# Will this change to a Trainium2 kernel pass its check?

The kernel runs 3 model parts in a row (opt350, modernb, gemma1b) on the 8 cores of one Trainium2 chip. It is written with Tile and Bass and kept as a source tree under src/, which a build step joins into one file. The check builds it, runs it in the instruction-level simulator with the race detector on, and compares the outputs with a reference. The source before the change passes.

## The change

~~~diff
--- a/src/common/consts.py
+++ b/src/common/consts.py
@@ -11,15 +11,15 @@
         self.select(self.causal[:], [[-1, P]], 0, 1, ALU.is_ge, MASKED)
         self.ones = self.arena.small.tile([P, P], BF16, name="ones", bufs=1)
         self.nc.gpsimd.memset(self.ones[:], 1.0)
-        self.row_pick = self.make("row_pick", [6, 6, 64], [[-1, 6], [0, 64]])
+        self.first_row, self.rest_rows = self.make("first_row", [3, 64], [[0, 64]]), self.make("rest_rows", [3, 64], [[0, 64]], 1.0, 0.0)
         for eps in (1e-5, 1e-6):
             self.arena.const(eps)
     def select(self, ap, pattern, base, mult, op, fill):
         self.nc.gpsimd.affine_select(out=ap, in_=ap, pattern=pattern, compare_op=op, fill=fill, base=base, channel_multiplier=mult)
-    def make(self, name, shape, pattern, base=0, mult=1):
+    def make(self, name, shape, pattern, other=0.0, here=1.0):
         t = self.arena.small.tile(list(shape), BF16, name=name, bufs=1)
-        self.nc.gpsimd.memset(t[:], 0.0)
-        self.select(t[:], pattern, base, mult, ALU.not_equal, 1.0)
+        self.nc.gpsimd.memset(t[:], other)
+        self.select(t[:], pattern, 0, 1, ALU.not_equal, here)
         return t
     def core_number(self):
         self.pid = self.nc.sync.partition_id()
--- a/src/common/stream.py
+++ b/src/common/stream.py
@@ -21,9 +21,10 @@
         ctx, sem = self.ctx, self.ring[self.n % RING]
         self.n += 1
         engine = engine or ctx.nc.sync
-        size = sum(columns(out) for out, _ in transfers) * transfers[0][0].shape[0] * 2
-        self.done = self.arrival[name] = max(self.done, ctx.nc.busy["tensor"] + 2.0) + max(size / RATE, ISSUE * len(transfers))
-        with ctx.tc.tile_critical(name=f"load_{name}", done={(sem, 16 * len(transfers)): [ctx.arena(name)[:]]}):
+        size = sum(columns(out) * out.shape[0] for out, _ in transfers) * 2
+        self.done = max(self.done, ctx.nc.busy["tensor"] + 2.0) + max(size / RATE, ISSUE * len(transfers))
+        self.arrival |= dict.fromkeys(name.split(), self.done)
+        with ctx.tc.tile_critical(name=f"load_{name.split()[0]}", done={(sem, 16 * len(transfers)): [ctx.arena(n)[:] for n in name.split()]}):
             if after is not None:
                 section = ctx.tc.active_crit_inst
                 info = mybir.DependencyInfo(mybir.DependencyClass.Sync, mybir.DependencyReason.DATA)
--- a/src/common/tiled.py
+++ b/src/common/tiled.py
@@ -1,6 +1,5 @@
 from src.common.base import ALU, BF16, F32, P
 from src.common.norms import rsqrt
-from src.common.pe import copy
 class Rows:
     def __init__(self, m, D, ranges=None):
         self.m, self.D, self.ranges = m, D, ranges or P // m
@@ -17,10 +16,6 @@
         for j in range(rows.ranges):
             lhsT, rhs = step(j)
             nc.tensor.matmul(out=out[rows.part(j)], lhsT=lhsT, rhs=rhs, start=first and i == 0, stop=last and i == n - 1, tile_position=(0, rows.m * j), skip_group_check=resume)
-def spread_row(ctx, rows, name, step):
-    ps = ctx.arena.bank([P, rows.width])
-    accumulate_tiled(ctx.nc, rows, ps, [step])
-    copy(ctx, ctx.arena(name)[:], ps[:])
 def row_stats(ctx, pieces, m, eps, out):
     nc, A = ctx.nc, ctx.arena
     stats = A.work("t_stats", [P, nc.vector.BN_STATS_DIM], F32)
--- a/src/gemma1b/load.py
+++ b/src/gemma1b/load.py
@@ -25,25 +25,23 @@
     ]:
         ctx.stream.later(name, make)
 def load_vectors(ctx):
-    nc, A, ins = ctx.nc, ctx.arena, ctx.ins
-    row = lambda name: ins[f"gemma1b_{name}"][:].rearrange("(o c) -> o c", o=1)
-    ctx.stream.load("g_gain_rows", [(A("g_gain_rows")[i : i + 1], row(name)) for i, name in enumerate(GAINS)])
+    nc, A, parts = ctx.nc, ctx.arena, []
+    for i, name in enumerate(GAINS):
+        raw, row = A(f"g_raw{i}"), ctx.ins[f"gemma1b_{name}"][:].rearrange("(o c) -> o c", o=1)
+        nc.real.gpsimd.memset(raw[:, 256:], 0.0)
+        parts += [(raw[32 * j : 32 * j + 32, :width], row[:, at : at + width].to_broadcast([32, width])) for j, (at, width) in enumerate(SPLIT)]
+    ctx.stream.load(" ".join(f"g_raw{i}" for i in range(len(GAINS))), parts)
     ctx.g = {"columns": Columns(ctx, [f"gemma1b_{n}" for n in ("g_qn", "g_kn", "cos", "sin")], rows="g_vectors")}
     mean = ctx.g["mean"] = A.small.tile([P, P], F32, name="g_mean", bufs=1)
     nc.real.gpsimd.memset(mean[:], 1 / 256)
+def gains(ctx):
+    for i, name in enumerate(GAINS):
+        t = ctx.g[name] = ctx.arena.small.tile([P, WIDE], F32, name=f"g_{name}", bufs=1)
+        ctx.nc.real.gpsimd.tensor_scalar(out=t[:], in0=ctx.arena(f"g_raw{i}")[:], scalar1=1.0, scalar2=None, op0=ALU.add)
+    yield FREE
 def constants(ctx):
-    yield ctx.stream.need("g_gain_rows", "g_vectors")
-    nc, A, small, raw = ctx.nc, ctx.arena, ctx.g, ctx.arena("g_gain_rows")
-    for i, name in enumerate(GAINS):
-        ps = A.bank([P, WIDE])
-        for j, (at, width) in enumerate(SPLIT):
-            nc.tensor.matmul(out=ps[32 * j : 32 * j + 32, :width], lhsT=ctx.consts.row_pick[:4, i, :32], rhs=raw[:, at : at + width], start=True, stop=True, tile_position=(0, 32 * j))
-        small[name] = A.small.tile([P, WIDE], F32, name=f"g_{name}", bufs=1)
-        nc.vector.memset(small[name][:, 256:], 0.0)
-        yield FREE
-        for rows, cols in ((slice(0, 128), slice(0, 256)), (slice(0, 32), slice(256, 384))):
-            nc.vector.tensor_scalar(out=small[name][rows, cols], in0=ps[rows, cols], scalar1=1.0, scalar2=None, op0=ALU.add)
-        yield FREE
+    yield ctx.stream.need("g_vectors")
+    nc, A, small = ctx.nc, ctx.arena, ctx.g
     small["columns"].turn()
     nq, cols = HEADS * SEQ, small["columns"]
     gain = small["qk_gain"] = A.small.tile([P, 2, nq + SEQ], F32, name="g_qk_gain", bufs=1)
--- a/src/gemma1b/plan.py
+++ b/src/gemma1b/plan.py
@@ -16,7 +16,7 @@
     Buf("g_wup", (128, KC, FH), BF16, "g_load_d", "g_up", over="g_kT"),
     *(Buf(f"g_wdown{i}", (FC, 4, D), BF16, born, "g_down") for i, born in enumerate(("g_load_w", "g_load_d"))),
     Buf("g_vectors", (6, 128), BF16, "o_load", "g_tables"),
-    Buf("g_gain_rows", (4, D), BF16, "o_load", "g_tables"),
+    *(Buf(f"g_raw{i}", (128, WIDE), BF16, "o_load", "g_gains") for i in range(4)),
     Buf("g_p", (128, 1152), BF16, "g_scores", "g_mix"),
     Buf("g_x", (128, WIDE), BF16, "g_in", "g_proj"),
     Buf("g_x4", (128, WIDE), F32, "g_proj", "g_out"),
--- a/src/opt350/finish.py
+++ b/src/opt350/finish.py
@@ -1,14 +1,14 @@
 from src.common.base import ALU, BF16
 from src.common.tiled import accumulate_tiled, row_stats
 from src.opt350.config import BLOCKS, D, EPS, T
-from src.opt350.load import row_step, spread
+from src.opt350.load import row_step
 STORE = 96
 def finish(ctx, b):
     nc, A, consts, rows, i = ctx.nc, ctx.arena, ctx.consts, b.rows, b.i
     partR, x1, y = A(f"o_partR{i}"), A(f"o_x1{i}"), A(f"o_y{i}")
     ps = A.bank([128, rows.width])
     held = i == 1 and A.hold(ps)
-    steps = [lambda j: (consts.ident[:, rows.part(j)], x1[:]), row_step(ctx, b, "b_down")]
+    steps = [lambda j: (consts.ident[:, rows.part(j)], x1[:]), row_step(ctx, b, consts.rest_rows)]
     steps += [lambda j, g=g: (consts.group[:, g, : b.own], partR[:, g, rows.cols(j)]) for g in range(b.groups)]
     accumulate_tiled(nc, rows, ps, steps)
     yield
@@ -18,9 +18,6 @@
     nc.vector.scalar_tensor_tensor(out=ps[:], in0=ps[:], scalar=mean, in1=A(f"o_g_m{i}")[:], op0=ALU.subtract, op1=ALU.mult)
     nc.vector.scalar_tensor_tensor(out=y[:], in0=ps[:], scalar=rstd, in1=A(f"o_b_m{i}")[:], op0=ALU.mult, op1=ALU.add)
     held and A.free(held)
-    yield
-def gains(ctx, b):
-    spread(ctx, b, "g_m", "b_m")
     yield
 def send_y0(ctx):
     parts = []
--- a/src/opt350/load.py
+++ b/src/opt350/load.py
@@ -1,11 +1,10 @@
 from concourse import bass
 from src.common.base import P
-from src.common.lanes import FREE
 from src.common.stream import matrix
-from src.common.tiled import spread_row
 from src.common.vectors import Columns
 from src.opt350.config import TT
-ROWS = ("b_o", "b_down", "g_a", "b_a", "g_m", "b_m")
+ROWS = ("b_o", "b_down", "b_a")
+GAINS = ("g_a", "g_m", "b_m")
 COLUMNS = ("b_q", "b_k", "b_up", "g_a", "b_a")
 def load_x(ctx):
     nc, A, ins = ctx.nc, ctx.arena, ctx.ins
@@ -38,13 +37,15 @@
     A, ins, load = ctx.arena, ctx.ins, ctx.stream.load
     load("o_wup", matrix(A("o_wup")[:].rearrange("p k m c -> p k (m c)"), ins["opt350_w_up"][:, :]))
     load("o_wdown", matrix(A("o_wdown")[:], ins["opt350_w_down"][:, :]))
-def row_step(ctx, b, name):
-    pick, rows = ctx.consts.row_pick[: len(ROWS), ROWS.index(name), : b.own], ctx.arena("o_rows")
-    return lambda j: (pick, rows[:, b.rows.cols(j)])
-def early_gains(ctx, b):
-    spread(ctx, b, "g_a", "b_a")
-    yield FREE
-def spread(ctx, b, *names):
-    for name in names:
-        spread_row(ctx, b.rows, f"o_{name}{b.i}", row_step(ctx, b, name))
+def load_gains(ctx, b):
+    rows, parts = b.rows, []
+    for name in GAINS:
+        vector = ctx.ins[f"opt350_{name}"]
+        for j in range(rows.ranges):
+            src = vector[rows.cols(j)].rearrange("(o c) -> o c", o=1).to_broadcast([b.own, rows.width])
+            parts.append((ctx.arena(f"o_{name}{b.i}")[rows.part(j)], src))
+    ctx.stream.load(" ".join(f"o_{name}{b.i}" for name in GAINS), parts)
+def row_step(ctx, b, pick):
+    rows = ctx.arena("o_rows")
+    return lambda j: (pick[:, : b.own], rows[:, b.rows.cols(j)])
 
--- a/src/opt350/plan.py
+++ b/src/opt350/plan.py
@@ -26,7 +26,7 @@
     Buf("o_wo", (128, KC, D), BF16, "o_load", "o_proj1"),
     Buf("o_wup", (128, KC, FM, 128), BF16, "o_load", "o_ffn1"),
     Buf("o_wdown", (128, FM, D), BF16, "o_load", "o_ffn1"),
-    Buf("o_rows", (6, D), BF16, "o_load", "o_sum1"),
+    Buf("o_rows", (3, D), BF16, "o_load", "o_sum1"),
 ]
 for b in BLOCKS:
     i, w = b.i, b.rows.width
@@ -37,15 +37,13 @@
         Buf(f"o_x1Tg{i}", (128, KC, b.own), BF16, f"o_proj{i}", f"o_proj{i}"),
         Buf(f"o_x1T{i}", (128, KC, b.own), BF16, f"o_proj{i}", f"o_gather{i}"),
         *(Buf(name, (128, 8, piece.stop - piece.start, b.own), BF16, "o_qkv0", f"o_ffn{i}") for name, piece in b.pieces.items()),
-        Buf(f"o_x1g{i}", (128, w), BF16, f"o_gather{i}", f"o_gather{i}"),
         Buf(f"o_x1{i}", (128, w), BF16, f"o_gather{i}", f"o_sum{i}"),
         *(Buf(f"o_hT{i}{m}", (128, b.n), BF16, f"o_ffn{i}", f"o_ffn{i}") for m in range(FM)),
         *(Buf(f"o_part{i}{g}", (128, D), BF16, f"o_ffn{i}", f"o_ffn{i}", over=" ".join(b.pieces), at=2 * D * g) for g in range(b.groups)),
         Buf(f"o_partR{i}", (128, b.groups, D), BF16, "o_qkv0", f"o_sum{i}"),
         Buf(f"o_y{i}", (128, w), BF16, f"o_ffn{i}", "m_proj1"),
-        Buf(f"o_g_a{i}", (128, w), BF16, f"gains{i}", f"o_gather{i}"),
-        Buf(f"o_b_a{i}", (128, w), BF16, f"gains{i}", f"o_gather{i}"),
-        Buf(f"o_g_m{i}", (128, w), BF16, f"gainsm{i}", f"o_sum{i}"),
-        Buf(f"o_b_m{i}", (128, w), BF16, f"gainsm{i}", f"o_sum{i}"),
+        Buf(f"o_g_a{i}", (128, w), BF16, "o_load", f"o_gather{i}"),
+        Buf(f"o_g_m{i}", (128, w), BF16, "o_load", f"o_sum{i}"),
+        Buf(f"o_b_m{i}", (128, w), BF16, "o_load", f"o_sum{i}"),
     ]
 
--- a/src/opt350/proj.py
+++ b/src/opt350/proj.py
@@ -14,7 +14,7 @@
     wo, mixR, x = A("o_wo"), A(f"o_mixR{i}"), A(f"o_xown{i}")
     y = A.bank([128, rows.width])
     held = b.i == 1 and A.hold(y)
-    steps = [lambda j: (consts.ident[:, rows.part(j)], x[:]), row_step(ctx, b, "b_o")]
+    steps = [lambda j: (consts.ident[:, rows.part(j)], x[:]), row_step(ctx, b, consts.first_row)]
     steps += [lambda j, r=r: (mixR[:, r], wo[:, r, rows.cols(j)]) for r in range(KC)]
     accumulate_tiled(nc, rows, y, steps)
     A.traced.add(f"projected{i}")
@@ -42,8 +42,6 @@
     keep_x1(ctx, b)
     yield SENT
 def keep_x1(ctx, b):
-    real, A, i = ctx.nc.real, ctx.arena, b.i
-    t, hat = A(f"o_x1g{i}"), A(f"o_hat{i}")
-    real.gpsimd.tensor_tensor(out=t[:], in0=hat[:], in1=A(f"o_g_a{i}")[:], op=ALU.mult)
-    real.gpsimd.tensor_tensor(out=A(f"o_x1{i}")[:], in0=t[:], in1=A(f"o_b_a{i}")[:], op=ALU.add)
+    A, i = ctx.arena, b.i
+    ctx.nc.real.gpsimd.tensor_tensor(out=A(f"o_x1{i}")[:], in0=A(f"o_hat{i}")[:], in1=A(f"o_g_a{i}")[:], op=ALU.mult)
 
--- a/src/schedule.py
+++ b/src/schedule.py
@@ -29,8 +29,8 @@
 PHASES = [
     ("o_load", "", "", ""),
     ("", "", "o_qkv0 o_attn0", ""),
-    ("m_load_a", "o_proj0 o_gather0 o_ffn0", "o_xT1 gains0 windows o_qkv1 ropes o_attn1", ""),
-    ("m_load_f", "o_sum0 m_norm0 m_qkv0 m_keys0", "o_attn1b o_mix1 gains1 o_proj1 o_gather1", "gainsm0 gainsm1"),
+    ("m_load_a", "o_proj0 o_gather0 o_ffn0", "o_xT1 windows o_qkv1 ropes o_attn1", "g_gains"),
+    ("m_load_f", "o_sum0 m_norm0 m_qkv0 m_keys0", "o_attn1b o_mix1 o_proj1 o_gather1", ""),
     ("g_load_k", "m_attnf", "o_ffn1", "g_tables"),
     ("", "m_projf m_ffnf g_in", "switch o_sum1 o_y0", "g_keys behind_g_keys"),
     ("g_load_w", "g_qkv g_rope", "room", ""),
@@ -41,12 +41,12 @@
 ]
 PHASE_OF = {name: i for i, row in enumerate(PHASES) for names in row for name in names.split()}
 NEEDS = {
-    "o_gather0": "gains0", "m_norm0": "windows ropes", "g_scores": "g_keys", "switch": "m_keys0",
-    "g_qkv": "g_tables switch", "g_keys": "m_keys0", "m_keys1": "switch",
+    "m_norm0": "windows ropes", "g_scores": "g_keys", "switch": "m_keys0",
+    "g_qkv": "g_gains g_tables switch", "g_keys": "m_keys0", "m_keys1": "switch",
     "g_swap": "switch", "g_up": "m_qkv1", "m_attn0": "m_keys0", "m_proj0": "m_attn0",
-    "o_sum1": "gainsm1", "m_hid0": "m_attn1", "m_hid1": "m_hid0", "m_ffn": "h_of_g_up",
+    "m_hid0": "m_attn1", "m_hid1": "m_hid0", "m_ffn": "h_of_g_up",
 }
-FASTER = {"g_up": "m_attn1", "o_sum0": "o_proj1 gainsm0", "o_y0": "g_qkv"}
+FASTER = {"g_up": "m_attn1", "o_sum0": "o_proj1", "o_y0": "g_qkv"}
 REQUIRES = {name: f"{NEEDS.get(name, '')} {FASTER.get(name, '')}" for name in {**NEEDS, **FASTER}}
 TURNS = {"o_ffn0": ("o_attn1b", "o_mix1"), "m_proj0": ("m_attn1",)}
 LOADS = {
@@ -59,11 +59,10 @@
     return {
         "o_qkv0": lambda: [ctx.consts.products(), qkv.transpose_x(ctx, B0), ctx.consts.more_products(), qkv.qkv(ctx, B0, ctx.columns.turn)],
         "o_attn0": lambda: [attention.attend(ctx, B0.tiles), proj.exchange_mix(ctx, B0)],
-        "gains0": lambda: [load.early_gains(ctx, B0)],
-        "gains1": lambda: [load.early_gains(ctx, B1)],
         "o_xT1": lambda: [qkv.transpose_x(ctx, B1)],
         "windows": lambda: [m_tables.windows(ctx)],
         "ropes": lambda: [m_tables.ropes(ctx)],
+        "g_gains": lambda: [g_load.gains(ctx)],
         "g_tables": lambda: [g_load.constants(ctx)],
         "o_qkv1": lambda: [qkv.qkv(ctx, B1)],
         "o_proj0": lambda: [proj.project(ctx, B0)],
@@ -103,8 +102,6 @@
         "g_out": lambda: [g_finish.finish(ctx)],
         "m_attn0": lambda: [m_attend0()],
         "m_attn1": lambda: [m_attend1()],
-        "gainsm0": lambda: [finish.gains(ctx, B0)],
-        "gainsm1": lambda: [finish.gains(ctx, B1)],
         "switch": lambda: [switch(ctx)],
         "m_proj0": lambda: [m_ffn.project(ctx, SET0)],
         "m_hid0": lambda: [m_ffn.hidden(ctx, SET0, ("any", "turn"))],
@@ -148,6 +145,8 @@
         load.load_own(ctx, b)
     m_tables.load_rope(ctx)
     load.load_ffn(ctx)
+    for b in BLOCKS:
+        load.load_gains(ctx, b)
     g_load.load_vectors(ctx)
     m_tables.picks(ctx)
     m_tables.gaps(ctx)
~~~

## Review

The diff makes one load name several tiles and counts 16 per transfer on one ring semaphore. This read of src/common/stream.py, named by the diff, asks how load, need and the ring of semaphores order a load against its tiles.

~~~text
$ cat -n src/common/stream.py | sed -n '1,80p'
1	from concourse import mybir
2	from src.common.base import P
3	from src.common.lanes import At, columns
4	RUN = 1152
5	RING = 12
6	RATE = 0.26e6
7	ISSUE = 0.4
8	START = 2.0
9	def split(cols, most=RUN):
10	    return next(r for r in range(min(most, cols), 0, -1) if cols % r == 0)
11	def matrix(out, src, rows=P):
12	    cols = src.shape[1]
13	    r = split(cols)
14	    view = src.rearrange("(k p) c -> p k c", p=rows)
15	    return [(out[:, :, at : at + r], view[:, :, at : at + r]) for at in range(0, cols, r)]
16	class Stream:
17	    def __init__(self, ctx, behind):
18	        self.ctx, self.n, self.done, self.arrival, self.queue, self.behind = ctx, 0, START, {}, {}, behind
19	        self.ring = [ctx.tc.alloc_semaphore(f"stream{i}") for i in range(RING)]
20	    def load(self, name, transfers, engine=None, after=None):
21	        ctx, sem = self.ctx, self.ring[self.n % RING]
22	        self.n += 1
23	        engine = engine or ctx.nc.sync
24	        size = sum(columns(out) for out, _ in transfers) * transfers[0][0].shape[0] * 2
25	        self.done = self.arrival[name] = max(self.done, ctx.nc.busy["tensor"] + 2.0) + max(size / RATE, ISSUE * len(transfers))
26	        with ctx.tc.tile_critical(name=f"load_{name}", done={(sem, 16 * len(transfers)): [ctx.arena(name)[:]]}):
27	            if after is not None:
28	                section = ctx.tc.active_crit_inst
29	                info = mybir.DependencyInfo(mybir.DependencyClass.Sync, mybir.DependencyReason.DATA)
30	                ctx.tc.add_manual_dep(section, after.ins.name, info, reason="pace of the weight stream")
31	            for out, in_ in transfers:
32	                engine.dma_start(out=out, in_=in_).then_inc(sem, 16)
33	    def later(self, name, make):
34	        self.queue[name] = make
35	    def sent(self, exchange):
36	        arena = self.ctx.arena
37	        for name in self.behind.get(exchange, "").split():
38	            here, arena.now = arena.now, arena.phase_of[arena.bufs[name].born]
39	            self.load(name, self.queue.pop(name)(), after=self.ctx.nc.last_of[arena.lane])
40	            arena.now = here
41	    def need(self, *names):
42	        assert not any(name in self.queue for name in names), f"{names} are needed before schedule.LOADS starts them"
43	        return At(max(self.arrival[name] for name in names))
~~~

The ring holds 12 semaphores taken in turn (stream.py lines 5 and 21), and each section lists its tile at 16 per transfer (line 26). The call ctx.arena(name) leads to src/common/arena.py: how are buffers placed?

~~~text
$ cat -n src/common/arena.py | sed -n '1,80p'
1	import random
2	from dataclasses import dataclass, replace
3	from concourse import bass
4	from src.common.base import BANK_F32, BF16, F32
5	SBUF_BYTES = 189 * 1024
6	ALIGN = 64
7	MAIN_BANKS = 4
8	@dataclass(frozen=True)
9	class Buf:
10	    name: str
11	    shape: tuple
12	    dtype: object
13	    born: str
14	    dies: str
15	    over: str = ""
16	    at: int = 0
17	    @property
18	    def bytes(self):
19	        size = {BF16: 2, F32: 4}[self.dtype]
20	        for n in self.shape[1:]:
21	            size *= n
22	        return -(-size // ALIGN) * ALIGN
23	def pack(order, life):
24	    placed = []
25	    for b in order:
26	        lo, hi = life[b.name]
27	        offset = 0
28	        for start, end in sorted((o, o + q.bytes) for q, o in placed if life[q.name][0] <= hi and lo <= life[q.name][1]):
29	            if offset + b.bytes <= start:
30	                break
31	            offset = max(offset, end)
32	        placed.append((b, offset))
33	    return placed, max(o + b.bytes for b, o in placed)
34	def place(bufs, phase_of, limit=SBUF_BYTES, tries=800):
35	    every, bufs = bufs, [b for b in bufs if not b.over]
36	    life = {b.name: (phase_of[b.born], phase_of[b.dies]) for b in bufs}
37	    assert len(life) == len(bufs), "two buffers have one name"
38	    named = {b.name: b for b in bufs}
39	    glued = {b.over: [named[name] for name in b.over.split()] for b in every if b.over}
40	    for over, below in glued.items():
41	        size, above = sum(q.bytes for q in below), [b for b in every if b.over == over]
42	        assert all(b.at + b.bytes <= size for b in above), over
43	        span = min(life[q.name][0] for q in below), max(phase_of[b.dies] for b in above)
44	        life |= {q.name: span for q in below}
45	        if len(below) > 1:
46	            bufs = [q for q in bufs if q not in below] + [replace(below[0], shape=(1, size // 2), dtype=BF16)]
47	    assert all(lo <= hi for lo, hi in life.values()), [n for n, (lo, hi) in life.items() if lo > hi]
48	    order = sorted(bufs, key=lambda b: (-b.bytes, life[b.name]))
49	    best, top = pack(order, life)
50	    used = [sum(b.bytes for b in bufs if life[b.name][0] <= i <= life[b.name][1]) for i in range(max(phase_of.values()) + 1)]
51	    rng = random.Random(1)
52	    for _ in range(tries):
53	        if top == max(used):
54	            break
55	        new = list(order)
56	        for _ in range(rng.choice((1, 1, 2, 3))):
57	            new.insert(rng.randrange(len(new)), new.pop(rng.randrange(min(len(new), 40))))
58	        placed, height = pack(new, life)
59	        if height <= top:
60	            order, best, top = new, placed, height
61	    assert top <= limit, f"the plan needs {top} bytes of a partition, {limit} are there; live in each phase: {used}"
62	    offsets = {b.name: o for b, o in best}
63	    for over, below in glued.items():
64	        for q, next_one in zip(below, below[1:]):
65	            offsets[next_one.name] = offsets[q.name] + q.bytes
66	        offsets |= {b.name: offsets[below[0].name] + b.at for b in every if b.over == over}
67	    return offsets, top
68	class Arena:
69	    def __init__(self, tc, bufs, phase_of):
70	        self.tc = tc
71	        self.bufs = {b.name: b for b in bufs}
72	        self.offsets, self.top = place(bufs, phase_of)
73	        self.phase_of, self.now, self.lane = phase_of, 0, "main"
74	        self.tiles, self.consts, self.turns, self.traced = {}, {}, {}, set()
75	        self.bank_order, self.unread, self.held, self.bank_count = list(range(MAIN_BANKS)), set(), set(), {}
76	        self.fast_turn = 4
77	        self.fast_rests, self.quiet = True, [0.0] * 8
78	        self.before = {b.name: [q.name for q in bufs if self.shares(b, q) and phase_of[q.dies] <= phase_of[b.born] and q.dies != b.born] for b in bufs}
79	    def shares(self, b, q):
80	        at, to = self.offsets[b.name], self.offsets[q.name]
~~~

The order of loads matters because the ring wraps at 12 (stream.py line 5). The last diff hunk in src/schedule.py inserts load_gains before load_vectors, so this read asks which loads start in o_load, in which order, and what is built after them.

~~~text
$ cat -n src/schedule.py | sed -n '112,190p'
112	        "m_ffn": lambda: [m_ffn.ffn(ctx), m_finish.send_y1(ctx)],
113	        "m_proj1": lambda: [m_ffn.project(ctx, SET1)],
114	        "m_out": lambda: [m_finish.store_y1(ctx)],
115	    }
116	def opt_exchanges(ctx):
117	    A = ctx.arena
118	    outs = [A(f"o_{n}{b.i}")[:] for n in ("mixR", "partR") for b in BLOCKS] + [A(name)[:] for b in BLOCKS for name in b.pieces]
119	    outs += [A("m_all0")[:64]] + [A(n)[:] for n in ("m_vall0", "m_yall")]
120	    names = ["o_mix0", "o_x100", "o_part0", "m_keys0", "o_mix1", "o_x110", "o_x111", "o_part1"]
121	    return Exchange(ctx, names, outs)
122	def last_exchanges(ctx):
123	    A, ctx.y0, ctx.y1 = ctx.arena, finish.y0_buffer(ctx), m_finish.y1_buffer(ctx)
124	    ctx.nc.real.gpsimd.memset(A("g_parts")[:], 0.0)
125	    outs = [A("m_all1")[:64]] + [A(n)[:] for n in ("m_vall1", "g_rows", "g_mixR", "g_parts")] + [ctx.y0[:, :], ctx.y1[:, :]]
126	    return Exchange(ctx, ["g_qkv", "g_mix", "m_keys1", "g_parts", "y0", "y1"], outs)
127	START = 17.2
128	def room():
129	    yield FREE
130	def behind(ctx, stage):
131	    ctx.stream.sent(stage)
132	    yield FREE
133	def switch(ctx):
134	    ctx.collective.close()
135	    ctx.exchange = last_exchanges(ctx)
136	    ctx.exchange.open(ctx.collective)
137	    m_tables.mask(ctx, SET1)
138	    yield FREE
139	def first_loads(ctx):
140	    ctx.consts = Consts(ctx)
141	    load.load_x(ctx)
142	    load_table(ctx, COMMON_SET)
143	    load.load_rest_of_x(ctx)
144	    load.load_rows(ctx)
145	    load.load_wo(ctx)
146	    ctx.consts.core_number()
147	    for b in BLOCKS:
148	        load.load_own(ctx, b)
149	    m_tables.load_rope(ctx)
150	    load.load_ffn(ctx)
151	    g_load.load_vectors(ctx)
152	    m_tables.picks(ctx)
153	    m_tables.gaps(ctx)
154	    m_load.queue(ctx)
155	    g_load.queue(ctx)
156	def run(tc, ins, outs, stack):
157	    arena = Arena(tc, opt_plan.BUFS + m_plan.BUFS + g_plan.BUFS, PHASE_OF)
158	    arena.open(stack)
159	    ctx = SimpleNamespace(tc=tc, nc=Meter(tc.nc, arena), ins=ins, outs=outs, arena=arena, m={})
160	    ctx.stream, ctx.lanes = Stream(ctx, LOADS), Lanes(ctx)
161	    ctx.pipeline = [Steps(ctx), Pipeline(ctx, "main")]
162	    make = stages(ctx)
163	    order = lambda lane: [(name, whole(make[name])) for row in PHASES for name in row[lane].split()]
164	    with ordered(tc), ExitStack() as ctx.collective:
165	        first_loads(ctx)
166	        arena.traced |= {"o_load"}
167	        arena.now = PHASE_OF["o_qkv0"]
168	        ctx.exchange = opt_exchanges(ctx)
169	        ctx.exchange.open(ctx.collective)
170	        main = order(2)
171	        start, main = main[:2], main[2:]
172	        ctx.lanes.run({"fast": [], "main": start, "side": []}, REQUIRES)
173	        ctx.lanes.at_least(START)
174	        ctx.lanes.ready["fast"] = START + FLIGHTS["o_mix0"]
175	        ctx.lanes.run({"fast": order(1), "main": main, "side": order(3)}, REQUIRES, TURNS)
176	        assert not ctx.stream.queue, list(ctx.stream.queue)
177	def whole(make):
178	    for gen in make():
179	        yield from gen
~~~

Placement shares bytes when phase spans do not overlap, and first_loads runs load_gains after load_ffn; these lines do not show what a first use waits for. Arena.before at arena.py line 78 calls shares, which is cut off. This continues it: when is a tile made, which old tiles order it, and what traced and dies check?

~~~text
$ cat -n src/common/arena.py | sed -n '78,150p'
78	        self.before = {b.name: [q.name for q in bufs if self.shares(b, q) and phase_of[q.dies] <= phase_of[b.born] and q.dies != b.born] for b in bufs}
79	    def shares(self, b, q):
80	        at, to = self.offsets[b.name], self.offsets[q.name]
81	        return b is not q and at < to + q.bytes and to < at + b.bytes
82	    def can_make(self, name):
83	        return all(self.bufs[q].dies in self.traced for q in self.before[name])
84	    def can_start(self, stage):
85	        return all(self.can_make(b.name) for b in self.bufs.values() if b.born == stage and b.name not in self.tiles)
86	    def blockers(self, stage):
87	        return {b.name: [q for q in self.before[b.name] if self.bufs[q].dies not in self.traced] for b in self.bufs.values() if b.born == stage and not self.can_make(b.name)}
88	    def open(self, stack):
89	        tc = self.tc
90	        self.pool = stack.enter_context(tc.tile_pool(name="plan", bufs=1))
91	        self.small = stack.enter_context(tc.tile_pool(name="work", bufs=2))
92	        self.banks = stack.enter_context(tc.tile_pool(name="banks", bufs=1, space=bass.MemoryType.PSUM))
93	    def __call__(self, name):
94	        b = self.bufs[name]
95	        lo, hi = self.phase_of[b.born], self.phase_of[b.dies]
96	        assert lo <= self.now <= hi, f"{name} lives in phases {lo}..{hi} ({b.born}..{b.dies}), used in {self.now}"
97	        if name not in self.tiles:
98	            busy = [q for q in self.before[name] if self.bufs[q].dies not in self.traced]
99	            assert not busy, f"{name} lies on bytes of {busy}, which are still in use"
100	            self.tiles[name] = self.pool.tile(list(b.shape), b.dtype, name=name, offset=self.offsets[name])
101	        return self.tiles[name]
102	    def slot(self, name):
103	        n = self.turns[name] = self.turns.get(name, -1) + 1
104	        t = self(name)
105	        return t[:, n % t.shape[1]]
106	    def work(self, name, shape, dtype, bufs=2):
107	        name = f"{name}_{self.lane}"
108	        return self.small.tile(list(shape), dtype, name=name, tag=name, bufs=bufs)
109	    def const(self, value):
110	        if value not in self.consts:
111	            t = self.consts[value] = self.small.tile([128, 1], F32, name=f"const{len(self.consts)}", bufs=1)
112	            self.tc.nc.gpsimd.memset(t[:], value)
113	        return self.consts[value]
114	    def bank(self, shape, dtype=F32, tag="any"):
115	        tag = {
116	            ("fast", "any"): "fast", ("fast", "mix"): "fast", ("fast", "x2"): "turn",
117	            ("main", "any"): "main", ("main", "x2"): "mix", ("side", "any"): "main", ("side", "x2"): "main",
118	        }.get((self.lane, tag), tag)
119	        if tag not in ("main", "borrowed"):
120	            at = {"fast": self.fast_turn, "turn": 6, "mix": 7}[tag]
121	            if tag == "fast":
122	                at = 9 - at if at in self.held else at
123	                assert at not in self.held, "both banks of the fast lane are held"
124	                self.fast_turn, self.bank_count[at] = 9 - at, 1
125	            return self.bank_at(at, shape, dtype)
126	        return self.bank_at(self.take(1), shape, dtype)
127	    def next_bank(self, count=1):
128	        free = [at for at in range(0, MAIN_BANKS, count) if not {at, at + count - 1} & (self.unread | self.held)]
129	        return min(free, key=lambda at: max(map(self.bank_order.index, (at, at + count - 1))), default=None)
130	    def used(self, banks):
131	        self.bank_order = [at for at in self.bank_order if at not in banks] + sorted(banks)
132	    def take(self, count):
133	        at = self.next_bank(count)
134	        assert at is not None, f"no bank is free: {self.unread} are not read yet, {self.held} are held"
135	        self.used({at, at + count - 1})
136	        self.unread |= {at, at + count - 1}
137	        self.bank_count[at] = count
138	        return at
139	    def idle_bank(self, now):
140	        banks = [at for at in (4, 5) if self.fast_rests and at not in self.held] + [self.next_bank()]
141	        at = next((at for at in banks if at is not None and self.quiet[at] <= now), None)
142	        return None if at is None else self.bank_at(at, [128, BANK_F32], F32)
143	    def bank_pair(self):
144	        return self.bank_at(self.take(2), [128, 2 * BANK_F32], F32)
145	    def fast_pair(self):
146	        assert not self.held & {4, 5}
147	        self.bank_count[4] = 2
148	        return self.bank_at(4, [128, 2 * BANK_F32], F32)
149	    def was_read(self, name, until):
150	        if name.startswith("bank"):
~~~

The load order still lacks the number of sections. The diff changes ROWS and adds GAINS and load_gains in src/opt350/load.py; this read asks how many stream loads that file issues and what rows of o_rows hold which vectors.

~~~text
$ cat -n src/opt350/load.py | sed -n '1,52p'
1	from concourse import bass
2	from src.common.base import P
3	from src.common.lanes import FREE
4	from src.common.stream import matrix
5	from src.common.tiled import spread_row
6	from src.common.vectors import Columns
7	from src.opt350.config import TT
8	ROWS = ("b_o", "b_down", "g_a", "b_a", "g_m", "b_m")
9	COLUMNS = ("b_q", "b_k", "b_up", "g_a", "b_a")
10	def load_x(ctx):
11	    nc, A, ins = ctx.nc, ctx.arena, ctx.ins
12	    x = lambda i: (A(f"o_x{i}")[:], ins["opt350_x"][i * P : (i + 1) * P, :])
13	    for i in range(2):
14	        out, src = x(i)
15	        ctx.stream.load(f"o_x{i}", [(out[:, c], src[:, c]) for c in (slice(0, 512), slice(512, 1024))], (nc.sync, nc.scalar)[i])
16	    for n, name in enumerate("qkv"):
17	        src = ins[f"opt350_w_{name}"][:, :].rearrange("(p k) c -> p k c", p=P)
18	        ctx.stream.load(f"o_w{name}", [(A(f"o_w{name}")[:], src)], (nc.scalar, nc.sync, nc.sync)[n])
19	        if n == 0:
20	            ctx.columns = Columns(ctx, [f"opt350_{n}" for n in COLUMNS] + ["modernb_g_a", "modernb_g_m"])
21	    ctx.stream.load("o_b_v", [(A("o_b_v")[:], ins["opt350_b_v"][:].rearrange("(o c) -> o c", o=1))])
22	def load_rest_of_x(ctx):
23	    for i in range(2, TT):
24	        ctx.stream.load(f"o_x{i}", [(ctx.arena(f"o_x{i}")[:], ctx.ins["opt350_x"][i * P : (i + 1) * P, :])])
25	def load_rows(ctx):
26	    row = lambda name: ctx.ins[f"opt350_{name}"][:].rearrange("(o c) -> o c", o=1)
27	    ctx.stream.load("o_rows", [(ctx.arena("o_rows")[n : n + 1], row(name)) for n, name in enumerate(ROWS)])
28	def load_own(ctx, b):
29	    rows, parts = b.rows, []
30	    x = ctx.ins["opt350_x"][b.cols, :].rearrange("(s t) (j c) -> s j t c", s=8, j=rows.ranges)
31	    for j in range(rows.ranges):
32	        src = x[bass.ds(ctx.consts.pid, 1), j].rearrange("o t c -> (o t) c")
33	        parts.append((ctx.arena(f"o_xown{b.i}")[rows.part(j)], src))
34	    ctx.stream.load(f"o_xown{b.i}", parts)
35	def load_wo(ctx):
36	    ctx.stream.load("o_wo", matrix(ctx.arena("o_wo")[:], ctx.ins["opt350_w_o"][:, :]))
37	def load_ffn(ctx):
38	    A, ins, load = ctx.arena, ctx.ins, ctx.stream.load
39	    load("o_wup", matrix(A("o_wup")[:].rearrange("p k m c -> p k (m c)"), ins["opt350_w_up"][:, :]))
40	    load("o_wdown", matrix(A("o_wdown")[:], ins["opt350_w_down"][:, :]))
41	def row_step(ctx, b, name):
42	    pick, rows = ctx.consts.row_pick[: len(ROWS), ROWS.index(name), : b.own], ctx.arena("o_rows")
43	    return lambda j: (pick, rows[:, b.rows.cols(j)])
44	def early_gains(ctx, b):
45	    spread(ctx, b, "g_a", "b_a")
46	    yield FREE
47	def spread(ctx, b, *names):
48	    for name in names:
49	        spread_row(ctx, b.rows, f"o_{name}{b.i}", row_step(ctx, b, name))
~~~

load_rows fills one o_rows partition per name, load_own is one section each, and tiles are placed at explicit offsets once the earlier users are traced (arena.py lines 97-100). Open: reuse of a stream semaphore, memset before load, a bound on 16 per transfer. Which lines of lib/concourse handle done in a critical section?

~~~text
$ grep -rnE 'def tile_critical|crit_done|\bdone\b|async_done|MAX_SEM|SEM_MAX|max_sem|sem.*(overflow|too large|maximum)' lib/concourse
(library or docs, not printed)
~~~

Open from the diff: the padding of the gemma gains turns from 0 into 1, o_x1 loses b_a, g_raw adds 4 tiles, and a load carries len(SPLIT) times 4 transfers. Which lines of src/ define SPLIT, WIDE, GAINS and ROWS, and which use row_pick, o_x1, g_gain tiles, arrival or need?

~~~text
$ grep -rnE 'SPLIT\b|WIDE =|GAINS =|row_pick|o_x1\{|"o_x1|x1g|ctx\.g\[|g_g|arrival|stream\.(load|need)|class Block|Block\(|BLOCKS =|b_a\b' src
src/opt350/proj.py:12:    yield ctx.stream.need("o_wo")
src/opt350/proj.py:30:    t, x1T, n = A(f"o_x1Tg{i}"), A(f"o_x1T{i}"), rows.chunks // len(b.pieces)
src/opt350/proj.py:37:        nc.vector.tensor_tensor(out=view(x1T), in0=view(t), in1=cols("opt350_b_a"), op=ALU.add)
src/opt350/proj.py:38:        ctx.exchange.send(f"o_x1{i}{at}", A(name)[:], x1T[:, piece], gather="R p k t -> S p R k t")
src/opt350/proj.py:39:        ctx.exchange.arrive(f"o_x1{i}{at}")
src/opt350/proj.py:46:    t, hat = A(f"o_x1g{i}"), A(f"o_hat{i}")
src/opt350/proj.py:48:    real.gpsimd.tensor_tensor(out=A(f"o_x1{i}")[:], in0=t[:], in1=A(f"o_b_a{i}")[:], op=ALU.add)
src/opt350/config.py:8:class Block:
src/opt350/config.py:16:        self.pieces = {"o_x1R00": slice(0, KC)} if i == 0 else {"o_x1R10": slice(0, half), "o_x1R11": slice(half, KC)}
src/opt350/config.py:24:BLOCKS = (Block(0, 0, 256), Block(1, 256, 512))
src/opt350/plan.py:37:        Buf(f"o_x1Tg{i}", (128, KC, b.own), BF16, f"o_proj{i}", f"o_proj{i}"),
src/opt350/plan.py:38:        Buf(f"o_x1T{i}", (128, KC, b.own), BF16, f"o_proj{i}", f"o_gather{i}"),
src/opt350/plan.py:40:        Buf(f"o_x1g{i}", (128, w), BF16, f"o_gather{i}", f"o_gather{i}"),
src/opt350/plan.py:41:        Buf(f"o_x1{i}", (128, w), BF16, f"o_gather{i}", f"o_sum{i}"),
src/opt350/plan.py:47:        Buf(f"o_b_a{i}", (128, w), BF16, f"gains{i}", f"o_gather{i}"),
src/opt350/finish.py:8:    partR, x1, y = A(f"o_partR{i}"), A(f"o_x1{i}"), A(f"o_y{i}")
src/opt350/ffn.py:10:    yield ctx.stream.need("o_wup")
src/opt350/ffn.py:23:    yield ctx.stream.need("o_wdown")
src/opt350/load.py:8:ROWS = ("b_o", "b_down", "g_a", "b_a", "g_m", "b_m")
src/opt350/load.py:9:COLUMNS = ("b_q", "b_k", "b_up", "g_a", "b_a")
src/opt350/load.py:15:        ctx.stream.load(f"o_x{i}", [(out[:, c], src[:, c]) for c in (slice(0, 512), slice(512, 1024))], (nc.sync, nc.scalar)[i])
src/opt350/load.py:18:        ctx.stream.load(f"o_w{name}", [(A(f"o_w{name}")[:], src)], (nc.scalar, nc.sync, nc.sync)[n])
src/opt350/load.py:21:    ctx.stream.load("o_b_v", [(A("o_b_v")[:], ins["opt350_b_v"][:].rearrange("(o c) -> o c", o=1))])
src/opt350/load.py:24:        ctx.stream.load(f"o_x{i}", [(ctx.arena(f"o_x{i}")[:], ctx.ins["opt350_x"][i * P : (i + 1) * P, :])])
src/opt350/load.py:27:    ctx.stream.load("o_rows", [(ctx.arena("o_rows")[n : n + 1], row(name)) for n, name in enumerate(ROWS)])
src/opt350/load.py:34:    ctx.stream.load(f"o_xown{b.i}", parts)
src/opt350/load.py:36:    ctx.stream.load("o_wo", matrix(ctx.arena("o_wo")[:], ctx.ins["opt350_w_o"][:, :]))
src/opt350/load.py:38:    A, ins, load = ctx.arena, ctx.ins, ctx.stream.load
src/opt350/load.py:42:    pick, rows = ctx.consts.row_pick[: len(ROWS), ROWS.index(name), : b.own], ctx.arena("o_rows")
src/opt350/load.py:45:    spread(ctx, b, "g_a", "b_a")
src/opt350/qkv.py:9:        yield ctx.stream.need(f"o_x{i}")
src/gemma1b/config.py:8:SPLIT = [(0, 384), (384, 256), (640, 256), (896, 256)]
src/gemma1b/config.py:9:WIDE = 384
src/gemma1b/plan.py:19:    Buf("g_gain_rows", (4, D), BF16, "o_load", "g_tables"),
src/gemma1b/plan.py:27:    Buf("g_rows", (TOK, QKV), F32, "switch", "g_scores", over="o_x1R10 o_x1R11", at=6144),
src/gemma1b/plan.py:32:    Buf("g_mixR", (64, HD), BF16, "switch", "g_proj", over="o_x1R10 o_x1R11", at=6912),
src/gemma1b/plan.py:34:    Buf("g_gelu", (128, FT), F32, "g_up", "g_up"),
src/gemma1b/tiled.py:3:from src.gemma1b.config import D, EPS, SPLIT, WIDE
src/gemma1b/tiled.py:31:    todo = [pairs_of(j, at, width) for j, (at, width) in enumerate(SPLIT)]
src/gemma1b/tiled.py:34:        for j, (_, width) in enumerate(SPLIT):
(91 lines in all)
~~~

This follows the earlier hit at tile_rust.pyi line 849, the declaration of tile_critical. How does a section with done reach waits at its readers, what orders it after a memset of the same tile, and what happens when the same semaphore is reused by a later section?

~~~text
$ cat -n lib/concourse/tile_rust.pyi | sed -n '845,920p'
(library or docs, not printed)
~~~

The stub declares done as a map from semaphore and value to access patterns and shows no further rule; peak memory stays open. Which pages under docs/ state what a done semaphore promises and the reuse rule?

~~~text
$ grep -rnE 'done=|done`|tile_critical|semaphore.*(255|256|max|limit|bits|reus)|(65535|32767)' docs
(library or docs, not printed)
~~~

The diff opens another question: gains() fills columns 256 to 384 of partitions 32 and up with 1 instead of 0, as raw is 0 there and 1 is added. Which lines of gemma1b read these gain tiles, memset the padding of g_x or g_x4, or sum over WIDE?

~~~text
$ grep -rnE 'GAINS|WIDE|g_pre|ctx\.g\b|memset|g_x4|g_x\"' src/gemma1b
src/gemma1b/config.py:9:WIDE = 384
src/gemma1b/plan.py:3:from src.gemma1b.config import CH, D, FC, FH, FT, HD, KC, QKV, S, SEQ, TOK, WIDE
src/gemma1b/plan.py:21:    Buf("g_x", (128, WIDE), BF16, "g_in", "g_proj"),
src/gemma1b/plan.py:22:    Buf("g_x4", (128, WIDE), F32, "g_proj", "g_out"),
src/gemma1b/plan.py:23:    Buf("g_h", (128, WIDE), BF16, "g_in", "g_up"),
src/gemma1b/plan.py:25:    Buf("g_junk", (128, WIDE), BF16, "g_in", "g_out"),
src/gemma1b/plan.py:37:    Buf("g_part", (128, WIDE), BF16, "g_down", "g_out"),
src/gemma1b/plan.py:38:    Buf("g_y", (128, WIDE), BF16, "g_out", "g_out"),
src/gemma1b/plan.py:39:    Buf("g_parts", (128, 8, WIDE), BF16, "switch", "g_out", over="o_qT o_kT o_v"),
src/gemma1b/tiled.py:3:from src.gemma1b.config import D, EPS, SPLIT, WIDE
src/gemma1b/tiled.py:26:def zero_bank(ctx, shape=(128, WIDE)):
src/gemma1b/tiled.py:28:    ctx.nc.vector.memset(ps[:], 0.0)
src/gemma1b/finish.py:4:from src.gemma1b.config import SPLIT, TOK, WIDE
src/gemma1b/finish.py:15:    z = A.bank([128, WIDE])
src/gemma1b/finish.py:20:    nc.vector.scalar_tensor_tensor(out=z[:], in0=z[:], scalar=rstd[0], in1=ctx.g["g_m2"][:], op0=ALU.mult, op1=ALU.mult)
src/gemma1b/finish.py:22:    nc.vector.tensor_tensor(out=y[:], in0=z[:], in1=A("g_x4")[:], op=ALU.add)
src/gemma1b/attention.py:10:    qT, knT = ctx.g["qT"], ctx.g["kT"]
src/gemma1b/attention.py:12:    nc.vector.memset(rest[64:], MASKED)
src/gemma1b/attention.py:26:    ctx.g["scores"] = [(0, pair), (1024, rest)]
src/gemma1b/attention.py:37:    nc, A, p, banks = ctx.nc, ctx.arena, ctx.arena("g_p"), ctx.g["scores"]
src/gemma1b/attention.py:54:    ctx.g["rec"] = rec
src/gemma1b/attention.py:59:    rec, pT = ctx.g["rec"], A("g_pT")
src/gemma1b/attention.py:69:    nc.vector.memset(out[:], 0.0)
src/gemma1b/ffn.py:11:    ctx.nc.real.gpsimd.memset(ctx.arena("g_mixS")[:], 0.0)
src/gemma1b/ffn.py:12:    ctx.g["y"] = ctx.arena.hold(zero_bank(ctx))
src/gemma1b/ffn.py:28:    y, wo = ctx.g["y"], A("g_wo")
src/gemma1b/ffn.py:33:    x4 = A("g_x4")
src/gemma1b/ffn.py:34:    nc.vector.scalar_tensor_tensor(out=y[:], in0=y[:], scalar=rstd[0], in1=ctx.g["g_a2"][:], op0=ALU.mult, op1=ALU.mult)
src/gemma1b/ffn.py:35:    nc.vector.tensor_tensor(out=x4[:], in0=y[:], in1=A("g_x")[:], op=ALU.add)
src/gemma1b/ffn.py:40:    nc, A, x4, w = ctx.nc, ctx.arena, ctx.arena("g_x4"), [ctx.arena("g_wgate"), ctx.arena("g_wup")]
src/gemma1b/ffn.py:44:    nc.vector.scalar_tensor_tensor(out=h[:], in0=x4[:], scalar=rstd[0], in1=ctx.g["g_m"][:], op0=ALU.mult, op1=ALU.mult)
src/gemma1b/ffn.py:58:    ctx.g["z"] = zero_bank(ctx)
src/gemma1b/ffn.py:70:    ps = ctx.g["z"]
src/gemma1b/load.py:6:from src.gemma1b.config import CH, FC, HEADS, KVC, QC, SEQ, SPLIT, WIDE
src/gemma1b/load.py:7:GAINS = ("g_a", "g_a2", "g_m", "g_m2")
src/gemma1b/load.py:30:    ctx.stream.load("g_gain_rows", [(A("g_gain_rows")[i : i + 1], row(name)) for i, name in enumerate(GAINS)])
src/gemma1b/load.py:31:    ctx.g = {"columns": Columns(ctx, [f"gemma1b_{n}" for n in ("g_qn", "g_kn", "cos", "sin")], rows="g_vectors")}
src/gemma1b/load.py:32:    mean = ctx.g["mean"] = A.small.tile([P, P], F32, name="g_mean", bufs=1)
src/gemma1b/load.py:33:    nc.real.gpsimd.memset(mean[:], 1 / 256)
src/gemma1b/load.py:36:    nc, A, small, raw = ctx.nc, ctx.arena, ctx.g, ctx.arena("g_gain_rows")
(53 lines in all)
~~~

The docs search pointed to 02-tile.md lines 118-175, where counts in done are said to start at the section's entry. The padding question: ffn.py lines 12 and 34 and tiled.py line 28 show a zeroed bank, while finish.py line 15 stays open. What orders two sections with one semaphore?

~~~text
$ cat -n docs/trainium-docs/programming-models/02-tile.md | sed -n '133,178p'
(library or docs, not printed)
~~~

The docs lines show that counts start at section entry, that this core's increments of a listed semaphore wait for the total of the section before (increments from other cores do not), and that body accesses wait for earlier work on their tensors, so ring reuse and memset order hold. Arena.before still gates bytes freed by g_gains. Which LOADS start phase 3 buffers, and behind which exchanges?

~~~text
$ cat -n src/schedule.py | sed -n '27,62p'
27	from src.opt350.config import BLOCKS
28	B0, B1 = BLOCKS
29	PHASES = [
30	    ("o_load", "", "", ""),
31	    ("", "", "o_qkv0 o_attn0", ""),
32	    ("m_load_a", "o_proj0 o_gather0 o_ffn0", "o_xT1 gains0 windows o_qkv1 ropes o_attn1", ""),
33	    ("m_load_f", "o_sum0 m_norm0 m_qkv0 m_keys0", "o_attn1b o_mix1 gains1 o_proj1 o_gather1", "gainsm0 gainsm1"),
34	    ("g_load_k", "m_attnf", "o_ffn1", "g_tables"),
35	    ("", "m_projf m_ffnf g_in", "switch o_sum1 o_y0", "g_keys behind_g_keys"),
36	    ("g_load_w", "g_qkv g_rope", "room", ""),
37	    ("g_load_o", "g_scores g_mix", "m_norm1 m_qkv1", ""),
38	    ("g_load_d", "g_swap g_proj", "m_keys1 m_q1", ""),
39	    ("", "g_up g_down g_out", "m_attn0 m_attn1 m_proj1 m_hid1 m_ffn", "m_proj0 m_hid0"),
40	    ("", "", "m_out", ""),
41	]
42	PHASE_OF = {name: i for i, row in enumerate(PHASES) for names in row for name in names.split()}
43	NEEDS = {
44	    "o_gather0": "gains0", "m_norm0": "windows ropes", "g_scores": "g_keys", "switch": "m_keys0",
45	    "g_qkv": "g_tables switch", "g_keys": "m_keys0", "m_keys1": "switch",
46	    "g_swap": "switch", "g_up": "m_qkv1", "m_attn0": "m_keys0", "m_proj0": "m_attn0",
47	    "o_sum1": "gainsm1", "m_hid0": "m_attn1", "m_hid1": "m_hid0", "m_ffn": "h_of_g_up",
48	}
49	FASTER = {"g_up": "m_attn1", "o_sum0": "o_proj1 gainsm0", "o_y0": "g_qkv"}
50	REQUIRES = {name: f"{NEEDS.get(name, '')} {FASTER.get(name, '')}" for name in {**NEEDS, **FASTER}}
51	TURNS = {"o_ffn0": ("o_attn1b", "o_mix1"), "m_proj0": ("m_attn1",)}
52	LOADS = {
53	    "o_x100": "m_wq m_wk m_wv", "o_part0": "m_wo m_wgate", "o_x111": "m_wup", "m_keys0": "m_wdown g_wqkv g_k g_v",
54	    "m_keys1": "g_wo g_wdown0", "g_keys": "g_wgate", "g_mix": "g_wup g_wdown1",
55	}
56	def stages(ctx):
57	    attend1, attend1b, attend1c = attention.in_parts(ctx, B1)
58	    m_attend0, m_attend1 = m_attention.in_parts(ctx)
59	    return {
60	        "o_qkv0": lambda: [ctx.consts.products(), qkv.transpose_x(ctx, B0), ctx.consts.more_products(), qkv.qkv(ctx, B0, ctx.columns.turn)],
61	        "o_attn0": lambda: [attention.attend(ctx, B0.tiles), proj.exchange_mix(ctx, B0)],
62	        "gains0": lambda: [load.early_gains(ctx, B0)],
~~~

The diff places g_gains in phase 2, before g_qkv in phase 6, and the last lines name the loads behind exchanges; they do not show whether a phase 3 load can precede g_gains. Peak memory, finish.py lines 15-19 and other callers of make also stay open. Does the changed kernel pass the check?

## Verdict

1. The change loads OPT gains and gemma gains by broadcasting DMA instead of spreading rows by matmul, moves b_a into the sum of o_sum, and runs g_gains in phase 2. 2. Semaphores: the sections share a ring of 12 (stream.py 5, 21). The g_raw section adds 16 transfers times 16 = 256. Tile counts from the section's entry and makes this core's increments of a listed semaphore wait for the total of the section before; increments from other cores do not wait (02-tile.md 147, 157, 174). These loads are started by this core, so the shifted ring opens no race. 3. The memset of g_raw columns 256 and up overlaps the first SPLIT part; a body access waits for earlier work on its tensor (02-tile.md 153). Readers wait through the listed tiles. 4. Queues: the g_raw loads wait for memsets traced before the exchange opens (schedule.py 165-169), so no cycle was seen. 5. Values: first_row selects b_o, rest_rows sums b_down and b_a, which x1 now lacks; proj.py 37 adds b_a from its columns to x1T. Gemma padding becomes 1 instead of 0; for g_a2 the bank is zeroed (tiled.py 28, ffn.py 12). For finish.py 15-20 it is open. 6. Memory weighs most: four g_raw tiles take 4 times 768 = 3072 bytes and six OPT gain tiles now live from o_load. The limit is asserted in arena.py 61; the peak was not read, so this is open, as are a phase 3 load meeting arena.py 99 before g_gains and unseen callers of make. The kernel likely passes.

Forecast: passes.

## The check

~~~text
tile_stack_opt350_modernb_gemma1b.py: 40 modules, 2115 lines
Relative error of output 0 in the simulator: 4.012e-03
Relative error of output 1 in the simulator: 6.244e-03
Relative error of output 2 in the simulator: 9.276e-03
1 passed
~~~

## What the pass rests on

The check answered that the changed kernel passes, with 3 outputs within 9.3e-03. The candidate for its safety is the value 16 times the number of transfers that stream.py lists for every tile of one section. Which docs lines say when the detector names RaceCondition and when SemaphoreRace for a wait below the full count?

~~~text
$ grep -rnE 'SemaphoreRace|RaceCondition|semaphore race' docs
(library or docs, not printed)
~~~

src/ now holds the change. How do the section's done map and the load's transfers stand in the changed file?

~~~text
$ cat -n src/common/stream.py | sed -n '20,36p'
20	    def load(self, name, transfers, engine=None, after=None):
21	        ctx, sem = self.ctx, self.ring[self.n % RING]
22	        self.n += 1
23	        engine = engine or ctx.nc.sync
24	        size = sum(columns(out) * out.shape[0] for out, _ in transfers) * 2
25	        self.done = max(self.done, ctx.nc.busy["tensor"] + 2.0) + max(size / RATE, ISSUE * len(transfers))
26	        self.arrival |= dict.fromkeys(name.split(), self.done)
27	        with ctx.tc.tile_critical(name=f"load_{name.split()[0]}", done={(sem, 16 * len(transfers)): [ctx.arena(n)[:] for n in name.split()]}):
28	            if after is not None:
29	                section = ctx.tc.active_crit_inst
30	                info = mybir.DependencyInfo(mybir.DependencyClass.Sync, mybir.DependencyReason.DATA)
31	                ctx.tc.add_manual_dep(section, after.ins.name, info, reason="pace of the weight stream")
32	            for out, in_ in transfers:
33	                engine.dma_start(out=out, in_=in_).then_inc(sem, 16)
34	    def later(self, name, make):
35	        self.queue[name] = make
36	    def sent(self, exchange):
~~~

Line 27 of stream.py lists one full count for all tiles. Which lines of lib/ raise SemaphoreRace or describe a wait met by several increments?

~~~text
$ grep -rnE 'SemaphoreRace|RaceCondition|semaphore race' lib/concourse
(library or docs, not printed)
~~~

The grep shows SemaphoreRace as a kind of RaceCondition (race_detector.pyi 41-42) and no rule that separates them for this wait. The patch lists the tiles of a section with several names at 16, while the full count stays listed with no tiles. Does the detector then report a race?

The value 16 times the number of transfers on line 27 of src/common/stream.py makes readers of each tile in a section with several names wait until all its transfers have landed. With the tiles listed at 16, gains() may read a g_raw tile after 16 of the 256 increments, while its own broadcast DMAs are still in flight, and those 16 may come from different DMAs. The full count stays listed, so the next section on the semaphore keeps its order. The kernel should fail in the race detector.

~~~diff
--- a/src/common/stream.py
+++ b/src/common/stream.py
@@ -24,7 +24,7 @@
         size = sum(columns(out) * out.shape[0] for out, _ in transfers) * 2
         self.done = max(self.done, ctx.nc.busy["tensor"] + 2.0) + max(size / RATE, ISSUE * len(transfers))
         self.arrival |= dict.fromkeys(name.split(), self.done)
-        with ctx.tc.tile_critical(name=f"load_{name.split()[0]}", done={(sem, 16 * len(transfers)): [ctx.arena(n)[:] for n in name.split()]}):
+        with ctx.tc.tile_critical(name=f"load_{name.split()[0]}", done={(sem, 16 * len(transfers)): [], (sem, 16 if " " in name else 16 * len(transfers)): [ctx.arena(n)[:] for n in name.split()]}):
             if after is not None:
                 section = ctx.tc.active_crit_inst
                 info = mybir.DependencyInfo(mybir.DependencyClass.Sync, mybir.DependencyReason.DATA)
~~~

The build should succeed and the simulator's detector should stop the run with a race: likely SemaphoreRace, as a wait for 16 can be met by increments of several DMAs, otherwise RaceCondition on a g_raw or OPT gain tile.

~~~text
tile_stack_opt350_modernb_gemma1b.py: 40 modules, 2115 lines
E   concourse.bass_interp.WorkerRaceCondition: Worker process crashed during simulation: 1 (exit code 1), 2 (exit code 1), 3 (exit code 1), 4 (exit code 1), 5 (exit code 1), 6 (exit code 1), 7 (exit code 1), 8 (exit code 1)
E   Worker 1 raised bass_rust.SemaphoreRace: Pool (I-8432) waits for semaphore $109 stream8 >= 32, which can be met by SP (I-256) (incremented it to 32) and also by SP (I-267) (incremented it to 208): on hardware the wait may pass after either.
E   (The other workers' errors are in this exception's `raised`, and on stderr.)
1 failed
~~~

## Why

In src/common/stream.py, line 27 lists all tiles of a section, such as the four g_raw tiles, at 16 times its number of transfers on one ring semaphore. That version passed. With the tiles of sections naming several listed at 16 and the full count kept without tiles, all eight workers crashed. Worker 1 raised SemaphoreRace: Pool waited for stream8 >= 32, which SP I-256 (to 32) or SP I-267 (to 208) could meet. The message names no tile. The runs isolate this count, not ring reuse, the memset order before the g_raw loads, placement in arena.py or the gemma padding.

In these runs, listing a section's tiles at the count of all its transfers held, while listing the tiles of sections naming several at the count of one transfer raced.

Read before the verdict: src/common/stream.py:1-80, src/common/arena.py:1-80, src/schedule.py:112-190, src/common/arena.py:78-150, src/opt350/load.py:1-52, lib/concourse/tile_rust.pyi:845-920, docs/trainium-docs/programming-models/02-tile.md:133-178, src/schedule.py:27-62.
